# Will this change to a Trainium2 kernel pass its check?

The kernel runs 3 model parts in a row (persimmon, moonl, qwen317) on the 8 cores of one Trainium2 chip. It is written with Tile and Bass and kept as a source tree under src/, which a build step joins into one file. The check builds it, runs it in the instruction-level simulator with the race detector on, and compares the outputs with a reference. The source before the change passes.

## The change

~~~diff
--- a/src/ending.py
+++ b/src/ending.py
@@ -1,6 +1,5 @@
 from src.common.warm import keep
 from src.moonl import middle, mlp, tail
-from src.moonl import plan as moonl_plan
 from src.moonl.config import HIDDEN_BLOCKS, WIDTH
 from src.qwen317 import attend, enter, finish, prepare, project
 from src.qwen317 import plan as qwen317_plan
@@ -25,23 +24,22 @@
         for i, fill in enumerate(left):
             fill(m.banks[2 + i % 2])()
         keep(job, m.banks[7], 10)
-        arrived = gate_up.blocks(0, range(1))
+        gate_up.blocks(0, range(1))
         own = middle.flip(job, 1, normed, m.banks[4:6])
         middle.split_tokens(job, normed)
     x.gather(m.group1[:], own[:])
-    with job.section():
-        moonl_plan.load_down(job, [arrived])
-        qwen317_plan.load_weights(job, [arrived])
     with job.section():
         gate_up.blocks(0, range(1, 3))
         normed = middle.norm_rows(job, middle.sum_rows(job, 2, m.ring(4, 5, 6, 7)))
         gated = gate_up.blocks(0, range(3, HIDDEN_BLOCKS))
         job.result([m.group0], [gated])
-        gated = gate_up.blocks(1, range(HIDDEN_BLOCKS))
+        arrived = gate_up.blocks(1, range(1))
+        gated = gate_up.blocks(1, range(1, HIDDEN_BLOCKS))
         job.result([m.group1], [gated])
         own = middle.flip(job, 2, normed, m.banks[4:6])
         enter.selections(job)
         prepare.tables(job)
+        qwen317_plan.load_weights(job, [arrived])
     x.gather(m.group2[:], own[:])
     x.stack_rows(m.splits[:].rearrange("p j n -> p (j n)"), m.split_rows[16:32].rearrange("p j n -> p (j n)"))
     down(4, 0, 1)
--- a/src/handover.py
+++ b/src/handover.py
@@ -1,5 +1,6 @@
 from src.common.attend import advance
 from src.moonl import attention, enter, project
+from src.moonl import plan as moonl_plan
 from src.moonl.config import HALVES, ORDER, WIDTH, rows
 from src.persimmon import mlp, tail
 from src.qwen317 import plan as qwen317_plan
@@ -78,5 +79,7 @@
         qwen317_plan.load_output(job, [full])
     with job.tc.If(job.rank < 1):
         x.store(job.outs[0], pages, range(len(pages)))
+    with job.section():
+        moonl_plan.load_down(job)
     return units, steps
 
--- a/src/moonl/plan.py
+++ b/src/moonl/plan.py
@@ -28,7 +28,7 @@
     put("wlift", (128, 3, 512), BF16, 69120, (4, 7))
     put("wgu", (128, 12, 1024), BF16, 73728, (5, 9))
     put("wo2", (128, 2, 1536), BF16, 98304, (5, 8))
-    put("wdn2", (128, 4, 1536), BF16, 139264, (9, 10))
+    put("wdn2", (128, 4, 1536), BF16, 139264, (8, 10))
     put("qnT", (128, 2, 5, 128), BF16, 151552, (7, 8))
     put("knT", (128, 2, 5, 128), BF16, 154112, (7, 8))
     put("hid2T", (128, 4, 5, 128), BF16, 151552, (9, 10))
@@ -101,9 +101,9 @@
         for i in range(2):
             ks = slice(6 * i, 6 * i + 6)
             job.wgu_marks.append(load(m.wgu[:, ks, 512 * j : 512 * j + 512], w[:, ks, :], after))
-def load_down(job, after):
+def load_down(job):
     m = job.mem
     job.touch(m.wdn2)
     w = job.ins["moonl_w_down"].rearrange("(k p) c -> p k c", p=128)
-    job.wdn2_marks = [job.stream.load(m.wdn2[:, k : k + 2, :], w[:, k : k + 2, :], after) for k in (0, 2)]
+    job.wdn2_marks = [job.stream.load(m.wdn2[:, k : k + 2, :], w[:, k : k + 2, :]) for k in (0, 2)]
 
--- a/src/persimmon/opening.py
+++ b/src/persimmon/opening.py
@@ -2,7 +2,7 @@
 from src.common.stream import Batch
 from src.persimmon import norm_in, plan
 from src.persimmon.qkv import project
-from src.persimmon.rotate import Rotation, clear, spread_rows
+from src.persimmon.rotate import Rotation, clear, ones, spread_rows
 from src.persimmon.rotate import tables as turn_tables
 class Opening:
     def __init__(self, job):
@@ -23,6 +23,7 @@
         plan.load_own_rows(job, 0, batches[0])
         self.own = [[b.landed()] for b in batches]
         norms.constants(job)
+        ones(job)
         job.v_marks, job.qkT_marks = [None] * 6, [None] * 6
         clear(job)
         self.entry, self.rotation, self.sets, self.full = norm_in.Entry(job), Rotation(job), {}, {}
--- a/src/persimmon/plan.py
+++ b/src/persimmon/plan.py
@@ -42,7 +42,7 @@
     put("small_rows", (1, 896), BF16, 184256, (0, 0))
     put("norm_cols16", (128, 2, 16), BF16, 179968, (0, 0))
     put("norm_cols", (128, 2, 16), F32, 180032, (0, 0))
-    put("qkv_bias", (128, 768), BF16, 195072, (0.5, 0.5))
+    put("qkv_bias", (128, 768), BF16, 186368, (0.5, 0.5))
     put("room_b", (128, 32), F32, 180416, (0, 0))
     put("normed1", (48, 2048), BF16, 173056, (0, 0))
     put("table32", (128, 608), F32, 181248, (0, 0))
@@ -62,7 +62,7 @@
     put("rows0", (48, 2048), BF16, 196608, (0, 11))
     put("rows1", (48, 2048), BF16, 200704, (0, 11))
     for t in range(6):
-        put(f"page{t}", (128, 2048), BF16, 106496 + 4096 * t if t < 4 else 139264 + 4096 * (t - 4), (7, 8))
+        put(f"page{t}", (128, 2048), BF16, 106496 + 4096 * t if t < 4 else 139264 + 4096 * (t - 4), (7, 7))
     put("table16", (128, 608), BF16, 204800, (0, 11))
     put("vec_cols", (128, 128), F32, 212032, (0, 11))
     put("bias_rows", (33, 2048), BF16, 206432, (1, 7))
--- a/src/persimmon/rotate.py
+++ b/src/persimmon/rotate.py
@@ -5,10 +5,12 @@
 Op, Act = mybir.AluOpType, mybir.ActivationFunctionType
 AX = mybir.AxisListType
 PARTS = ((slice(0, TURN), slice(TURN, 2 * TURN), -1.0), (slice(TURN, 2 * TURN), slice(0, TURN), 1.0))
+def ones(job):
+    job.touch(job.mem.ones)
+    job.ones_ready = job.V.tick(job.dve.memset(job.mem.ones[:], 1.0))
 def spread_rows(job, landed, angles_landed, banks):
     m, pe = job.mem, job.pe
     job.touch(m.ones, m.small_rows, m.qkv_bias, m.head_gain, *(b.pair for b in banks))
-    job.ones_ready = job.V.tick(job.dve.memset(m.ones[:], 1.0))
     hold(pe, job.ones_ready, landed)
     pe.matmul(banks[0].f32, m.ones[:1, :], m.small_rows[:, :512], start=True, stop=True)
     full = job.P.tick(pe.matmul(banks[1].f32[:, :384], m.ones[:1, :], m.small_rows[:, 512:], start=True, stop=True))
--- a/src/qwen317/prepare.py
+++ b/src/qwen317/prepare.py
@@ -12,6 +12,7 @@
     full = job.P.tick(last)
     dst = m.kcache[:, 2 * pair : 2 * pair + 2, :].rearrange("p b k -> p (b k)")
     def copy():
+        job.touch(m.kcache, bank.pair)
         hold(job.act if pair % 2 else job.dve, full)
         if pair % 2:
             bank.free = job.A.tick(job.act.activation(dst, bank.b16, mybir.ActivationFunctionType.Copy))
~~~

## Review

The change moves wdn2, qkv_bias and the ones memset, and shortens the phases of page0 to page5. Which files does src/ hold, and how are they laid out?

~~~text
$ wc -l src/*
     1 src/NAME
   206 src/build.py
    35 src/common/arena.py
   141 src/common/attend.py
    47 src/common/exchange.py
    30 src/common/flip.py
    26 src/common/fold.py
    42 src/common/job.py
    25 src/common/norms.py
    26 src/common/order.py
    21 src/common/products.py
    21 src/common/stream.py
    54 src/common/tables.py
     7 src/common/warm.py
    87 src/ending.py
    81 src/handover.py
     9 src/main.py
    36 src/moonl/attention.py
    12 src/moonl/config.py
    77 src/moonl/enter.py
    52 src/moonl/middle.py
    41 src/moonl/mlp.py
   108 src/moonl/plan.py
    21 src/moonl/program.py
   121 src/moonl/project.py
    16 src/moonl/tail.py
    25 src/persimmon/attention.py
     8 src/persimmon/config.py
    55 src/persimmon/middle.py
    58 src/persimmon/mlp.py
    82 src/persimmon/norm_in.py
    95 src/persimmon/opening.py
   128 src/persimmon/plan.py
   110 src/persimmon/program.py
    15 src/persimmon/qkv.py
   107 src/persimmon/rotate.py
    17 src/persimmon/tail.py
    71 src/qwen317/attend.py
     5 src/qwen317/config.py
    57 src/qwen317/enter.py
    47 src/qwen317/finish.py
    75 src/qwen317/plan.py
    41 src/qwen317/prepare.py
    35 src/qwen317/project.py
    29 src/schedule.py
  2403 total
~~~

The listing shows src/persimmon/plan.py with 128 lines. Which tiles does it place near the new qkv_bias offset 186368 and the page tiles, and with which phases?

~~~text
$ cat -n src/persimmon/plan.py | sed -n '1,80p'
1	import concourse.bass as bass
2	from src.common import attend
3	from src.common.arena import BF16, F32
4	EIGHT = ("core_a", "core_b", "hbm")
5	SHARDS = {
6	    **{f"persimmon_w_{n}": (None, EIGHT) for n in ("q", "k", "v", "up")},
7	    **{f"persimmon_b_{n}": (EIGHT,) for n in ("q", "k", "v", "up")},
8	    **{f"persimmon_w_{n}": (EIGHT, None) for n in ("o", "down")},
9	}
10	VECTORS = [f"persimmon_{n}" for n in ("g_m", "b_m", "b_up")]
11	def place(mem):
12	    put = mem.place
13	    for t in range(3):
14	        put(f"input{t}", (128, 2048), BF16, 4096 * t, (0, 0))
15	    put("first1", (128, 8, 16, 48), BF16, 12288, (0, 0))
16	    put("gathered0", (128, 8, 16, 32), BF16, 24576, (1, 4))
17	    put("gathered1", (128, 8, 16, 16), BF16, 32768, (1, 4))
18	    put("gathered2", (128, 8, 16, 48), BF16, 36864, (1, 4))
19	    put("hT", (128, 16, 768), BF16, 24576, (0, 0))
20	    for i in range(6):
21	        put(f"recv{i}", (128, 2048), BF16, 4096 * i, (1, 11))
22	    put("wqkv", (128, 3, 16, 256), BF16, 49152, (0, 0))
23	    put("wup", (128, 16, 1024), BF16, 73728, (0, 4))
24	    put("wdn0", (128, 2, 2048), BF16, 106496, (3, 6))
25	    put("wdn1", (128, 6, 2048), BF16, 114688, (0, 6))
26	    put("qz", (128, 4, 768), BF16, 106496, (0, 2))
27	    put("wo", (128, 2, 2048), BF16, 139264, (0, 2))
28	    put("kT", (128, 2, 768), BF16, 147456, (1, 2))
29	    put("v", (128, 6, 256), BF16, 153600, (0, 2))
30	    put("hidT", (128, 8, 6, 128), BF16, 139264, (3, 6))
31	    for i in range(2):
32	        put(f"qk{i}", (128, 8, 64), F32, 156672 + 2048 * i, (0, 0))
33	        put(f"turned{i}", (128, 8, 64), F32, 160768 + 2048 * i, (0, 0))
34	        put(f"squares{i}", (128, 8, 64), F32, 164864 + 2048 * i, (0, 0))
35	        put(f"crossed{i}", (128, 8, 32), F32, 168960 + 1024 * i, (0, 0))
36	        put(f"qkr{i}", (128, 512), BF16, 171008 + 1024 * i, (0, 0))
37	        put(f"qk_sums{i}", (128, 16), F32, 180288 + 64 * i, (0, 1))
38	    put("turn_a", (128, 6, 2, 64), F32, 206432, (0.5, 0.5))
39	    put("turn_b", (128, 6, 2, 32), F32, 193536, (0.5, 0.5))
40	    put("angles", (128, 2, 6, 16), BF16, 177792, (0, 0))
41	    put("head_gain", (128, 2, 64), F32, 183744, (0, 0))
42	    put("small_rows", (1, 896), BF16, 184256, (0, 0))
43	    put("norm_cols16", (128, 2, 16), BF16, 179968, (0, 0))
44	    put("norm_cols", (128, 2, 16), F32, 180032, (0, 0))
45	    put("qkv_bias", (128, 768), BF16, 195072, (0.5, 0.5))
46	    put("room_b", (128, 32), F32, 180416, (0, 0))
47	    put("normed1", (48, 2048), BF16, 173056, (0, 0))
48	    put("table32", (128, 608), F32, 181248, (0, 0))
49	    put("vec_rows", (128, 128), BF16, 186048, (0, 0))
50	    put("base0", (49, 2048), BF16, 49152, (1, 2))
51	    put("res0", (48, 2048), F32, 156672, (1, 5))
52	    put("res1", (48, 2048), F32, 164864, (1, 7))
53	    for i in range(2):
54	        put(f"relu{i}", (128, 384), F32, 151552 + 1536 * i, (3, 4))
55	    attend.place(mem, "p_", 173056, (1, 2))
56	    for i in range(3):
57	        put(f"send{i}", (128, 2048), BF16, 181248 + 4096 * i, (1, 10))
58	    put("firstT1", (128, 16, 48), BF16, 195072, (0, 0))
59	    put("flipped0", (128, 16, 32), BF16, 193536, (1, 4))
60	    put("flipped1", (128, 16, 16), BF16, 194560, (1, 4))
61	    put("flipped2", (128, 16, 48), BF16, 195072, (1, 4))
62	    put("rows0", (48, 2048), BF16, 196608, (0, 11))
63	    put("rows1", (48, 2048), BF16, 200704, (0, 11))
64	    for t in range(6):
65	        put(f"page{t}", (128, 2048), BF16, 106496 + 4096 * t if t < 4 else 139264 + 4096 * (t - 4), (7, 8))
66	    put("table16", (128, 608), BF16, 204800, (0, 11))
67	    put("vec_cols", (128, 128), F32, 212032, (0, 11))
68	    put("bias_rows", (33, 2048), BF16, 206432, (1, 7))
69	    put("ones", (33, 128), BF16, 211776, (0, 7))
70	    put("room", (128, 32), F32, 210528, (0, 11))
71	    put("room2", (128, 32), F32, 210656, (0, 11))
72	    put("eps", (128, 2), F32, 210784, (0, 11))
73	def load_tile(job, t):
74	    x = getattr(job.mem, f"input{t}")
75	    job.touch(x)
76	    job.x_marks.append(job.stream.load(x[:], job.ins["persimmon_x"][128 * t : 128 * t + 128, :]))
77	def load_norm_columns(job, batch):
78	    m, ins = job.mem, job.ins
79	    job.touch(m.norm_cols16)
80	    for j, n in enumerate(("g_a", "b_a")):
~~~

In src/persimmon/plan.py new qkv_bias is 186368 to 187904, over send1 (185344 to 189440, phase 1 on). What does touch do in the job class?

~~~text
$ cat -n src/common/job.py | sed -n '1,42p'
1	from contextlib import contextmanager
2	from src.common.arena import Arena
3	from src.common.exchange import Exchange
4	from src.common.order import Clock, hold
5	from src.common.stream import Stream
6	class Job:
7	    def __init__(self, tc, ins, outs):
8	        self.tc, self.nc, self.ins, self.outs = tc, tc.nc, ins, outs
9	        nc = tc.nc
10	        self.pe, self.dve, self.act, self.pool, self.sp = nc.tensor, nc.vector, nc.scalar, nc.gpsimd, nc.sync
11	        self.P, self.V, self.A, self.G = (Clock(tc, f"{n}_count") for n in ("pe", "dve", "act", "pool"))
12	        self.mem = Arena(nc)
13	        self.early, self.late = tc.alloc_semaphore("section_open"), tc.alloc_semaphore("section_result")
14	        self.stream = Stream(self, depth=12)
15	        self.exchange = Exchange(self)
16	        self.rank_on_act, self._rank = self.act.partition_id(), None
17	        self.done, self.results, self.sends = None, [], 0
18	    @property
19	    def rank(self):
20	        if self._rank is None:
21	            self._rank = self.sp.partition_id()
22	        return self._rank
23	    @contextmanager
24	    def section(self):
25	        self.done, self.results = {(self.early, 1): [], (self.late, 1): []}, []
26	        with self.tc.tile_critical(done=self.done):
27	            self.pe.nop().then_inc(self.early, 1)
28	            yield
29	            hold(self.pool, *self.results)
30	            self.pool.nop().then_inc(self.late, 1)
31	        self.done = None
32	    def send_rows(self):
33	        self.sends = self.sends % 3 + 1
34	        return getattr(self.mem, f"send{self.sends - 1}")
35	    def touch(self, *tensors):
36	        listed = self.done[self.early, 1]
37	        for t in tensors:
38	            if all(t.name != x.name for x in listed):
39	                listed.append(t[:])
40	    def result(self, tensors, marks):
41	        self.done[self.late, 1] += [t[:] for t in tensors]
42	        self.results += marks
~~~

touch lists under section_open, which PE increments first (src/common/job.py line 27). What order do the sections of src/handover.py run in, and where do the page tiles and load_output stand?

~~~text
$ cat -n src/handover.py | sed -n '1,80p'
1	from src.common.attend import advance
2	from src.moonl import attention, enter, project
3	from src.moonl.config import HALVES, ORDER, WIDTH, rows
4	from src.persimmon import mlp, tail
5	from src.qwen317 import plan as qwen317_plan
6	def norm_entry(job, half):
7	    m = job.mem
8	    job.tail_marks[half] = tail.rows_out(job, HALVES[half], m.ring(6, 7))[-1:]
9	    own = getattr(m, f"rows{half}")[:, :WIDTH]
10	    return enter.norm(job, slice(0, rows(half)), own, job.tail_marks[half], m.entry_normed)
11	def first_half(job, banks):
12	    m, x = job.mem, job.exchange
13	    for t in range(5):
14	        out = job.send_rows()
15	        with job.section():
16	            if t == 3:
17	                project.widen_angles(job)
18	                attention.silence_copy(job)
19	            wait = job.up_ready, *job.wdn_marks
20	            if t == 4:
21	                copies, _ = mlp.down(job, t, out, banks, wait, range(2))
22	                normed = norm_entry(job, 0)
23	                copies += mlp.down(job, t, out, banks, wait, range(2, 4))[0]
24	            else:
25	                copies, _ = mlp.down(job, t, out, banks, wait)
26	            job.result([out], copies)
27	        x.scatter(getattr(m, f"recv{t}")[:], out[:])
28	    with job.section():
29	        own, flipped = enter.flip(job, 0, m.entry_normed, normed, "moonl_g_a", m.banks[4:6])
30	    x.gather(m.tokens0[:], own[:])
31	    return own, flipped
32	def second_half(job, banks, own, flipped):
33	    m, x, out = job.mem, job.exchange, job.send_rows()
34	    projection = project.Projection(job)
35	    with job.section():
36	        ready = enter.latent(job, 0, own, flipped, m.banks[6])
37	        first, _ = mlp.down(job, 5, out, banks, (), range(2))
38	        lat = enter.flip_latent(job, 0, ready, m.banks[7])
39	        job.touch(out)
40	    x.gather(m.latent0[:], lat[:])
41	    with job.section():
42	        normed = norm_entry(job, 1)
43	        rest, lowered = mlp.down(job, 5, out, banks, (), range(2, 4))
44	        job.result([out], [*first, *rest])
45	        own, flipped = enter.flip(job, 1, m.entry_normed, normed, "moonl_g_a", m.banks[4:6])
46	    x.gather(m.tokens1[:], own[:])
47	    x.scatter(m.recv5[:], out[:])
48	    with job.section():
49	        project.turn_tables(job, m.banks[4], [lowered])
50	        ready = enter.latent(job, 1, own, flipped, m.banks[6])
51	        asked = projection.queries(0)
52	        job.result([m.tokens0], [asked])
53	        lat = enter.flip_latent(job, 1, ready, m.banks[7])
54	    x.gather(m.latent1[:], lat[:])
55	    return projection
56	def down_and_entry(job):
57	    m, x, banks = job.mem, job.exchange, job.mem.ring(0, 1, 2, 3)
58	    job.tail_marks, job.normed2_read, job.latn_read = [None, None], None, None
59	    projection = second_half(job, banks, *first_half(job, banks))
60	    units = attention.begin(job, projection.marks)
61	    steps = units.tiles(ORDER, job.send_rows)
62	    with job.section():
63	        projection.arrange(0)
64	        projection.keys_values(0)
65	        advance(steps, 2)
66	        tail.rows_out(job, (5,), m.ring(4, 5, 7))
67	    pages = tail.pages(job)
68	    x.to_first(pages)
69	    with job.section():
70	        advance(steps, 2)
71	        projection.banks, projection.swap_banks = m.ring(0, 1, 7), m.ring(4)
72	        asked = projection.queries(1)
73	        job.result([m.tokens1], [asked])
74	        projection.arrange(1)
75	        full = projection.keys_values(1)
76	        qwen317_plan.load_small(job, [asked])
77	        qwen317_plan.load_keys(job, [full])
78	        qwen317_plan.load_output(job, [full])
79	    with job.tc.If(job.rank < 1):
80	        x.store(job.outs[0], pages, range(len(pages)))
~~~

For wdn2 over hidT, load_output holds full (src/handover.py line 78), after mlp.down. How do the entry and rotation in src/persimmon/opening.py follow on each other, around the moved ones memset?

~~~text
$ cat -n src/persimmon/opening.py | sed -n '1,80p'
1	from src.common import norms, tables
2	from src.common.stream import Batch
3	from src.persimmon import norm_in, plan
4	from src.persimmon.qkv import project
5	from src.persimmon.rotate import Rotation, clear, spread_rows
6	from src.persimmon.rotate import tables as turn_tables
7	class Opening:
8	    def __init__(self, job):
9	        m = self.mem = job.mem
10	        self.job, job.x_marks, job.wqkv_marks = job, [], [[], []]
11	        batches = [Batch(job, engine, f"own_rows{half}") for half, engine in enumerate((job.sp, job.act))]
12	        columns, self.rows, self.angles = (Batch(job, job.sp, f"{n}_landed") for n in ("columns", "rows", "angles"))
13	        job.act.preload_act_table_set("natural_log_exp_and_others")
14	        plan.load_own_rows(job, 1, batches[1])
15	        plan.load_tile(job, 0)
16	        plan.load_norm_columns(job, columns)
17	        tables.load(job)
18	        plan.load_projections(job, 0)
19	        plan.load_tile(job, 1)
20	        plan.load_projections(job, 1)
21	        plan.load_tile(job, 2)
22	        plan.load_rows(job, self.rows, self.angles)
23	        plan.load_own_rows(job, 0, batches[0])
24	        self.own = [[b.landed()] for b in batches]
25	        norms.constants(job)
26	        job.v_marks, job.qkT_marks = [None] * 6, [None] * 6
27	        clear(job)
28	        self.entry, self.rotation, self.sets, self.full = norm_in.Entry(job), Rotation(job), {}, {}
29	        self.flipped = self.entry.flipped
30	        self.entry.warm(m.banks[7])
31	        self.entry.stats(0)
32	        self.entry.root(0)
33	        tables.cast(job)
34	        norm_in.columns(job, columns.landed())
35	        self.entry.norm(0)
36	        self.enter(0)
37	        measured = norm_in.measure_own(job, self.own[1])
38	        self.entry.stats(1)
39	        normed = norm_in.norm_own(job, measured)
40	        self.entry.root(1)
41	        self.entry.norm(1)
42	        self.part(0, range(0, 8))
43	        job.touch(m.firstT1)
44	        marks, _ = norm_in.flip(job, m.normed1, norm_in.ROWS, m.firstT1, normed, m.banks[4:6])
45	        job.result([m.firstT1], marks)
46	    def spread(self, vectors):
47	        tables.vectors(self.job, vectors)
48	        spread_rows(self.job, self.rows.landed(), self.angles.landed(), self.banks(2))
49	        turn_tables(self.job)
50	    def arrange(self):
51	        marks = norm_in.arrange(self.job)
52	        plan.load_weights(self.job, marks[-2:])
53	        self.flipped.update(dict.fromkeys(range(3, 6), marks))
54	    def banks(self, t):
55	        return (self.mem.banks[t], self.mem.banks[3 + t]) if t < 3 else (self.mem.banks[1], self.mem.banks[3])
56	    def part(self, t, blocks):
57	        self.full[t] = project(self.job, t, self.flipped[t], *self.banks(t), blocks)
58	    def quarter(self, t, i):
59	        self.part(t, range(4 * i, 4 * i + 4))
60	    def begin(self, t):
61	        self.sets[t] = self.rotation.begin(t, self.full[t], *self.banks(t))
62	    def measure(self, t):
63	        self.rotation.measure(self.sets[t])
64	    def finish(self, t):
65	        self.rotation.finish(self.sets[t])
66	    def flip(self, t, bank):
67	        self.rotation.flip(t, self.sets[t], self.mem.banks[bank])
68	    def enter(self, t):
69	        self.entry.flip(t, self.mem.banks[6:8])
70	    def projections(self, vectors):
71	        e = self.entry
72	        e.stats(2)
73	        self.part(0, range(8, 16))
74	        self.enter(1)
75	        self.spread(vectors)
76	        e.root(2)
77	        e.norm(2)
78	        self.begin(0)
79	        self.part(1, range(0, 8))
80	        self.enter(2)
~~~

opening.py line 48 calls spread_rows with banks(2). In src/persimmon/rotate.py, which instructions write and read qkv_bias and ones?

~~~text
$ cat -n src/persimmon/rotate.py | sed -n '1,80p'
1	from concourse import mybir
2	from src.common.norms import inverse_root
3	from src.common.order import Ring, hold
4	from src.persimmon.config import EPS, HEAD, SCALE, TILES, TURN
5	Op, Act = mybir.AluOpType, mybir.ActivationFunctionType
6	AX = mybir.AxisListType
7	PARTS = ((slice(0, TURN), slice(TURN, 2 * TURN), -1.0), (slice(TURN, 2 * TURN), slice(0, TURN), 1.0))
8	def spread_rows(job, landed, angles_landed, banks):
9	    m, pe = job.mem, job.pe
10	    job.touch(m.ones, m.small_rows, m.qkv_bias, m.head_gain, *(b.pair for b in banks))
11	    job.ones_ready = job.V.tick(job.dve.memset(m.ones[:], 1.0))
12	    hold(pe, job.ones_ready, landed)
13	    pe.matmul(banks[0].f32, m.ones[:1, :], m.small_rows[:, :512], start=True, stop=True)
14	    full = job.P.tick(pe.matmul(banks[1].f32[:, :384], m.ones[:1, :], m.small_rows[:, 512:], start=True, stop=True))
15	    hold(job.dve, full)
16	    banks[0].free = job.V.tick(job.dve.tensor_copy(m.qkv_bias[:, :512], banks[0].f32))
17	    hold(job.act, full)
18	    job.act.activation(m.qkv_bias[:, 512:], banks[1].f32[:, :256], Act.Copy)
19	    gains = m.head_gain[:].rearrange("p j e -> p (j e)")
20	    banks[1].free = job.A.tick(job.act.activation(gains, banks[1].f32[:, 256:384], Act.Copy))
21	    job.spread_marks = [banks[0].free, banks[1].free]
22	    job.angles_landed = angles_landed
23	def tables(job):
24	    m, pool, G = job.mem, job.pool, job.G
25	    job.touch(m.turn_a, m.turn_b, m.angles, m.head_gain)
26	    hold(pool, *job.spread_marks, job.angles_landed)
27	    cos, sin = m.angles[:, 0], m.angles[:, 1]
28	    for j, scale in ((0, SCALE), (1, 1.0)):
29	        every = lambda cut: m.head_gain[:, j, cut].unsqueeze(1).broadcast_to([128, TILES, cut.stop - cut.start])
30	        rest = slice(2 * TURN, HEAD)
31	        for to, other, sign in PARTS:
32	            pool.tensor_tensor(m.turn_a[:, :, j, to], cos, every(to), Op.mult)
33	            last = G.tick(pool.tensor_tensor(m.turn_b[:, :, j, to], sin, every(other), Op.mult))
34	            hold(pool, last)
35	            last = G.tick(pool.tensor_scalar(m.turn_b[:, :, j, to], m.turn_b[:, :, j, to], sign * scale, None, Op.mult))
36	        last = G.tick(pool.tensor_copy(m.turn_a[:, :, j, rest], every(rest)))
37	        if scale != 1.0:
38	            hold(pool, last)
39	            last = G.tick(pool.tensor_scalar(m.turn_a[:, :, j, :], m.turn_a[:, :, j, :], scale, None, Op.mult))
40	    job.turn_ready = last
41	def clear(job):
42	    m = job.mem
43	    job.touch(m.qz)
44	    for half in range(2):
45	        other = slice(64 - 64 * half, 128 - 64 * half)
46	        job.q_cleared = job.G.tick(job.pool.memset(m.qz[other, half::2, :], 0.0))
47	        hold(job.pool, job.q_cleared)
48	class Scratch:
49	    def __init__(self, m, i):
50	        self.qk, self.turned, self.squares = (getattr(m, f"{n}{i}") for n in ("qk", "turned", "squares"))
51	        self.crossed, self.qkr, self.sums = (getattr(m, f"{n}{i}") for n in ("crossed", "qkr", "qk_sums"))
52	        self.squared = self.reduced = self.summed = self.flipped = self.ready = None
53	class Rotation:
54	    def __init__(self, job):
55	        self.job, self.sets = job, Ring([Scratch(job.mem, i) for i in range(2)])
56	    def begin(self, t, full, qk_bank, v_bank):
57	        job, m, s = self.job, self.job.mem, self.sets.next()
58	        dve, act, pool = job.dve, job.act, job.pool
59	        job.touch(m.qkv_bias, m.v, m.turn_a, m.turn_b, qk_bank.pair, v_bank.pair)
60	        job.touch(s.qk, s.turned, s.squares, s.crossed)
61	        hold(dve, full, s.squared, s.summed, *job.spread_marks)
62	        flat = s.qk[:].rearrange("p h e -> p (h e)")
63	        qk = qk_bank.free = job.V.tick(dve.tensor_tensor(flat, qk_bank.f32, m.qkv_bias[:, :512], Op.add))
64	        hold(act, qk, s.reduced)
65	        s.squared = job.A.tick(act.activation(s.squares[:], s.qk[:], Act.Square))
66	        v_bank.free = job.V.tick(dve.tensor_tensor(m.v[:, t, :], v_bank.f32[:, :256], m.qkv_bias[:, 512:], Op.add))
67	        job.v_marks[t] = v_bank.free
68	        four = lambda ap: ap.rearrange("p (j h) e -> p j h e", j=2)
69	        spread = lambda ap: ap.unsqueeze(2).broadcast_to([128, 2, 4, ap.shape[-1]])
70	        hold(pool, qk, job.turn_ready, s.ready)
71	        turned = job.G.tick(pool.tensor_tensor(four(s.turned[:]), four(s.qk[:]), spread(m.turn_a[:, t]), Op.mult))
72	        for to, other, _ in PARTS:
73	            crossed = four(s.crossed[:, :, to])
74	            last = job.G.tick(pool.tensor_tensor(crossed, four(s.qk[:, :, other]), spread(m.turn_b[:, t, :, to]), Op.mult))
75	        hold(pool, turned, last)
76	        both = s.turned[:, :, : 2 * TURN]
77	        s.summed = job.G.tick(pool.tensor_tensor(both, both, s.crossed[:], Op.add))
78	        return s
79	    def measure(self, s):
80	        job, dve = self.job, self.job.dve
~~~

src/persimmon/rotate.py lines 8 to 14: PE writes banks 2 and 5 with holds on ones_ready and landed only. Hazards: bank 5, send1 over qkv_bias, wdn2 over phase 8. Who reads banks before, in src/persimmon/norm_in.py?

~~~text
$ cat -n src/persimmon/norm_in.py | sed -n '1,80p'
1	from concourse import mybir
2	from src.common.flip import flip_rows
3	from src.common.norms import layer_stats, part_stats
4	from src.common.order import Ring, Slot, hold
5	from src.persimmon.config import BLOCKS, EPS
6	Op, Act = mybir.AluOpType, mybir.ActivationFunctionType
7	ROWS = 48
8	ON_ACT = (2, 5, 8, 11, 14)
9	def columns(job, landed):
10	    m = job.mem
11	    job.touch(m.norm_cols16, m.norm_cols)
12	    hold(job.dve, landed)
13	    job.norm_cols_ready = job.V.tick(job.dve.tensor_copy(m.norm_cols[:], m.norm_cols16[:]))
14	def measure_own(job, arrived):
15	    m, x = job.mem, job.mem.rows1
16	    job.touch(x, m.room)
17	    hold(job.dve, *arrived)
18	    last = part_stats(job, [(i, x[:, 512 * i : 512 * i + 512]) for i in range(4)], m.room[:ROWS, :])
19	    return layer_stats(job, last, EPS, m.room[:ROWS, :])
20	def norm_own(job, measured):
21	    m, (mean, scale, ready) = job.mem, measured
22	    job.touch(m.rows1, m.normed1, m.room)
23	    hold(job.dve, ready)
24	    return job.V.tick(job.dve.tensor_scalar(m.normed1[:], m.rows1[:], mean, scale, Op.subtract, Op.mult))
25	def flip(job, src, rows, out, normed, banks, each=None):
26	    m = job.mem
27	    job.touch(src, m.norm_cols)
28	    hold(job.dve, job.norm_cols_ready)
29	    hold(job.act, job.norm_cols_ready)
30	    block = lambda k: src[:].rearrange("p (c k) -> p k c", k=BLOCKS)[:, k, :]
31	    gain, bias = (lambda k: m.norm_cols[:, 0, k : k + 1]), (lambda k: m.norm_cols[:, 1, k : k + 1])
32	    return flip_rows(job, block, rows, BLOCKS, banks, out, gain, bias, (normed, job.tables_ready), each=each)
33	class Entry:
34	    def __init__(self, job):
35	        m = job.mem
36	        self.job, self.rooms, self.tile, self.flipped = job, Ring([Slot(m.room2), Slot(m.room_b)]), {}, {}
37	    def warm(self, bank):
38	        job, x = self.job, self.job.mem.input0
39	        job.touch(x, bank.pair)
40	        hold(job.pe, job.x_marks[0])
41	        for _ in range(8):
42	            last = job.pe.matmul(bank.f32, x[:, :128], x[:, :512], start=True, stop=True)
43	        self.warmed = job.P.tick(last)
44	    def stats(self, t):
45	        job, room, x = self.job, self.rooms.next(), getattr(self.job.mem, f"input{t}")
46	        job.touch(room.t, x)
47	        hold(job.dve, job.x_marks[t], room.free)
48	        self.tile[t] = x, room, part_stats(job, [(i, x[:, 512 * i : 512 * i + 512]) for i in range(4)], room.t[:])
49	    def root(self, t):
50	        x, room, last = self.tile[t]
51	        self.job.touch(room.t)
52	        self.tile[t] = x, room, layer_stats(self.job, last, EPS, room.t[:])
53	    def norm(self, t):
54	        job, act, dve = self.job, self.job.act, self.job.dve
55	        x, room, (mean, scale, ready) = self.tile[t]
56	        job.touch(x, room.t)
57	        hold(dve, ready, self.warmed)
58	        if t == 2:
59	            shifted = job.V.tick(dve.tensor_scalar(room.t[:, 28:29], mean, scale, -1.0, Op.mult, Op.mult))
60	            hold(act, shifted)
61	            room.free = job.A.tick(act.activation(x[:], x[:], Act.Identity, bias=room.t[:, 28:29], scale=scale))
62	        else:
63	            room.free = job.V.tick(dve.tensor_scalar(x[:], x[:], mean, scale, Op.subtract, Op.mult))
64	    def flip(self, t, banks):
65	        job, (x, room, _) = self.job, self.tile[t]
66	        job.touch(job.mem.hT)
67	        out = job.mem.hT[:, :, 128 * t : 128 * t + 128]
68	        self.flipped[t] = []
69	        flip(job, x, 128, out, room.free, banks, self.flipped[t])
70	def arrange(job):
71	    m, marks = job.mem, []
72	    src = m.first1
73	    job.touch(m.hT)
74	    for k in range(BLOCKS):
75	        dst = m.hT[:, k, 384:].rearrange("p (t r i) -> p r t i", t=3, r=8)
76	        part = src[:, :, k, :].rearrange("p r (t i) -> p r t i", i=16)
77	        if k in ON_ACT:
78	            marks.append(job.A.tick(job.act.activation(dst, part, Act.Copy)))
79	        else:
80	            marks.append(job.V.tick(job.dve.tensor_copy(dst, part)))
~~~

norm_in.flip hands its banks to flip_rows. Which engine copies the banks out in src/common/flip.py, and what does PE wait for?

~~~text
$ cat -n src/common/flip.py | sed -n '1,30p'
1	from concourse import mybir
2	from src.common.order import hold
3	Op, Act = mybir.AluOpType, mybir.ActivationFunctionType
4	def flip_rows(job, block, rows, blocks, banks, out, gain, bias=None, wait=(), keep=slice(None), each=None):
5	    pe, half, marks = job.pe, (blocks + 1) // 2, []
6	    runs = lambda ap: ap.rearrange("p (j i) -> p j i", i=16)
7	    job.touch(job.mem.table16)
8	    hold(pe, *wait)
9	    for which, bank in enumerate(banks):
10	        ks = range(half) if which == 0 else range(half, blocks)
11	        job.touch(bank.pair)
12	        hold(pe, bank.free)
13	        for at, k in enumerate(ks):
14	            last = pe.transpose(bank.b16[:, rows * at : rows * at + rows], block(k), job.ident[:rows, :rows])
15	        full = job.P.tick(last)
16	        hold(job.dve if which else job.act, full)
17	        for at, k in enumerate(ks):
18	            piece, dst = runs(bank.b16[:, rows * at : rows * at + rows])[:, keep], runs(out[:, k, :])
19	            if which == 0:
20	                last = job.act.activation(dst, piece, Act.Identity, bias=bias(k) if bias else 0.0, scale=gain(k))
21	            elif bias:
22	                last = job.dve.tensor_scalar(dst, piece, gain(k), bias(k), Op.mult, Op.add)
23	            else:
24	                last = job.dve.tensor_scalar(dst, piece, gain(k), None, Op.mult)
25	            if each is not None or at == len(ks) - 1:
26	                bank.free = (job.V if which else job.A).tick(last)
27	            if each is not None:
28	                each.append(bank.free)
29	        marks.append(bank.free)
30	    return marks, full
~~~

flip_rows copies bank 5 out on DVE (src/common/flip.py lines 16 to 24); spread_rows has no hold on bank.free, and its ones_ready tick used to follow these copies. In which order do the sections of src/persimmon/program.py run, and where does the gather of firstT1 stand?

~~~text
$ cat -n src/persimmon/program.py | sed -n '1,80p'
1	from src.common.attend import advance, finish
2	from src.common.order import Ring
3	from src.common.warm import keep
4	from src.persimmon import attention, middle, mlp
5	from src.persimmon.opening import Opening
6	def opening(job, vectors):
7	    m, x, waiting = job.mem, job.exchange, []
8	    def step():
9	        done = next(steps)
10	        if done:
11	            job.result([done[1]], done[2])
12	            waiting.append(done[:2])
13	    with x.block([m.first1[:]], sends=1):
14	        with job.section():
15	            first = Opening(job)
16	        x.gather(m.first1[:], m.firstT1[:])
17	    with job.section():
18	        first.projections(vectors)
19	        steps = attention.begin(job).tiles(range(6), job.send_rows)
20	        advance(steps, 2)
21	        for t in (3, 4, 5):
22	            for i in range(4):
23	                first.quarter(t, i)
24	                step()
25	                if i == 0:
26	                    first.flip(t - 2, 7)
27	                    first.measure(t - 1)
28	                if i == 1:
29	                    first.finish(t - 1)
30	            first.begin(t)
31	        step()
32	        first.flip(4, 7)
33	        first.measure(5)
34	        step()
35	        step()
36	        first.finish(5)
37	        step()
38	        first.flip(5, 7)
39	        first.close()
40	    return first.own, steps, waiting
41	def attention_and_up(job, own, steps, waiting, begun, raised):
42	    m, x = job.mem, job.exchange
43	    received = m.numbered("recv", range(6))
44	    def sums(group, n, bank):
45	        return middle.sum_rows(job, group, own[0], Ring([m.banks[bank]]), range(n, n + 1), True)
46	    def measure(group, n, marks):
47	        return middle.measure(job, group, marks, range(n, n + 1))
48	    def tile(t):
49	        _, rows, copies = finish(steps)
50	        job.result([rows], copies)
51	        return rows
52	    for t, rows in waiting:
53	        x.scatter(received[t][:], rows[:])
54	    with job.section():
55	        rows = tile(2)
56	    x.scatter(received[2][:], rows[:])
57	    with job.section():
58	        marks = sums(0, 0, 5)
59	        for n, bank in ((1, 4), (2, 5), (3, 4)):
60	            advance(steps, 1)
61	            before, marks = marks, sums(0, n, bank)
62	            measure(0, n - 1, before)
63	        rows = tile(3)
64	    x.scatter(received[3][:], rows[:])
65	    with job.section():
66	        rooted = middle.root(job, 0, measure(0, 3, marks))
67	        first = sums(1, 0, 5)
68	        advance(steps, 1)
69	        normed = middle.norm_rows(job, 0, rooted)
70	        second = sums(1, 1, 4)
71	        advance(steps, 1)
72	        own0 = middle.flip(job, 0, normed, m.banks[0:2])
73	    x.gather(m.gathered0[:], own0[:])
74	    with job.section():
75	        measure(1, 0, first)
76	        third = sums(1, 2, 5)
77	        advance(steps, 1)
78	        measure(1, 1, second)
79	        fourth = sums(1, 3, 4)
80	        measure(1, 2, third)
~~~

The first section builds Opening, and the next runs first.projections. What touches and holds does project in src/persimmon/qkv.py set for its banks?

~~~text
$ cat -n src/persimmon/qkv.py | sed -n '1,15p'
1	from src.common.order import hold
2	from src.persimmon.config import BLOCKS, COLS
3	def project(job, t, flipped, qk_bank, v_bank, blocks=range(BLOCKS)):
4	    m, pe = job.mem, job.pe
5	    job.touch(m.hT, m.wqkv, qk_bank.pair, v_bank.pair)
6	    if blocks.start == 0:
7	        hold(pe, qk_bank.free, v_bank.free)
8	    for k in blocks:
9	        hold(pe, flipped[k])
10	        if k % 8 == 0:
11	            hold(pe, *job.wqkv_marks[k // 8])
12	        rows, first, last = m.hT[:, k, 128 * t : 128 * t + 128], k == 0, k == BLOCKS - 1
13	        pe.matmul(qk_bank.f32, rows, m.wqkv[:, 0:2, k, :], start=first, stop=last)
14	        end = pe.matmul(v_bank.f32[:, :COLS], rows, m.wqkv[:, 2, k, :], start=first, stop=last)
15	    return job.P.tick(end)
~~~

In which order do spread, begin and flip follow in the last lines of src/persimmon/opening.py?

~~~text
$ cat -n src/persimmon/opening.py | sed -n '70,95p'
70	    def projections(self, vectors):
71	        e = self.entry
72	        e.stats(2)
73	        self.part(0, range(8, 16))
74	        self.enter(1)
75	        self.spread(vectors)
76	        e.root(2)
77	        e.norm(2)
78	        self.begin(0)
79	        self.part(1, range(0, 8))
80	        self.enter(2)
81	        self.part(1, range(8, 16))
82	        self.measure(0)
83	        self.begin(1)
84	        self.finish(0)
85	        self.part(2, range(0, 16))
86	        self.arrange()
87	        self.measure(1)
88	        self.begin(2)
89	        self.finish(1)
90	        self.flip(0, 7)
91	        tables.columns(self.job, self.mem.banks[6])
92	    def close(self):
93	        plan.load_bias_rows(self.job, [self.sets[5].summed, self.sets[5].ready])
94	        plan.load_base(self.job, [self.full[5]])
95	        self.job.result([self.mem.hT], [self.full[5]])
~~~

For the split of block group 1 in the ending, what state does GateUp.blocks in src/moonl/mlp.py keep between a first range and a second, and which mark does it return?

~~~text
$ cat -n src/moonl/mlp.py | sed -n '1,41p'
1	from concourse import mybir
2	from src.common.order import Ring, Slot, hold
3	from src.common.products import partial_sums
4	from src.moonl.config import BLOCKS, GROUPS, HIDDEN_BLOCKS, HIDDEN_PLACES, WIDTH
5	Op, Act = mybir.AluOpType, mybir.ActivationFunctionType
6	class GateUp:
7	    def __init__(self, job):
8	        m = job.mem
9	        self.job, self.banks = job, m.ring(0, 1, 2, 3)
10	        self.silus = Ring([Slot(m.silu0), Slot(m.silu1)])
11	    def blocks(self, group, which):
12	        job, m, pe, act, dve = self.job, self.job.mem, self.job.pe, self.job.act, self.job.dve
13	        tokens, tiles = getattr(m, f"group{group}"), GROUPS[group]
14	        width, first = 128 * len(tiles), HIDDEN_PLACES[tiles[0]]
15	        job.touch(m.wgu, m.hid2T, tokens)
16	        hold(pe, *job.wgu_marks)
17	        for h in which:
18	            slot, fulls, banks = self.silus.next(), [], [self.banks.next() for _ in range(2)]
19	            for j, bank in enumerate(banks):
20	                job.touch(bank.pair, slot.t)
21	                hold(pe, bank.free)
22	                for k in range(BLOCKS):
23	                    w = m.wgu[:, k, 512 * j + 128 * h : 512 * j + 128 * h + 128]
24	                    last = pe.matmul(bank.f32[:, :width], w, tokens[:, :, k, :], start=k == 0, stop=k == BLOCKS - 1)
25	                fulls.append(job.P.tick(last))
26	            hold(act, fulls[0], slot.free)
27	            banks[0].free = job.A.tick(act.activation(slot.t[:, :width], banks[0].f32[:, :width], Act.Silu))
28	            hold(dve, fulls[1], banks[0].free)
29	            order = dict(r=8, t=len(tiles))
30	            out = m.hid2T[:, h, first : first + len(tiles), :].rearrange("p t (r i) -> p r t i", r=8)
31	            gate = slot.t[:, :width].rearrange("p (r t i) -> p r t i", **order)
32	            up = banks[1].f32[:, :width].rearrange("p (r t i) -> p r t i", **order)
33	            banks[1].free = slot.free = job.V.tick(dve.tensor_tensor(out, gate, up, Op.mult))
34	        self.ready = slot.free
35	        return fulls[1]
36	def down(job, tile, out, banks, wait):
37	    m = job.mem
38	    job.touch(m.hid2T, m.wdn2)
39	    rows = lambda k: m.hid2T[:, k, HIDDEN_PLACES[tile], :]
40	    weights = lambda k, cut: m.wdn2[:, k, cut]
41	    return partial_sums(job, banks, rows, HIDDEN_BLOCKS, weights, range(WIDTH // 512), out, (wait, *job.wdn2_marks))
~~~

src/moonl/mlp.py keeps its banks and slots across ranges and returns a PE mark, so the split of group 1 holds. Does bank 5 race?

## Verdict

1. The change moves the ones memset into the first section, qkv_bias off firstT1, wdn2 to the handover, and the load of the qwen317 weights behind a group 1 mark.
2. Bank 5: opening.py line 44 flips into banks 4 and 5; flip.py lines 16 to 26 copy bank 5 out on DVE. In the next section spread_rows writes bank 5 on PE (banks(2), opening.py lines 48 and 55), holding only ones_ready and landed, not bank.free. Before, the memset ticked behind those copies on DVE. Now it ticks ahead of them. PE work between uses tile 0 marks, wqkv_marks, tables_ready, norm(1) and the frees of banks 6 and 7, all set before the copies.
3. qkv_bias at 186368 to 187904 clears small_rows and vec_rows (end 186304). send1 lies over it; its first write against begin(5) was not followed, so this stays open, likely lesser.
4. wdn2 over hidT: load_output (handover.py line 78) first held full, a PE mark after mlp.down. Over page4 and page5, Tile orders the alias behind the store, likely enough.
5. The split of group 1: GateUp.blocks keeps its banks and slots across ranges, and arrived is a real PE mark, so the split holds.
6. The heaviest risk is step 2: PE overwrites bank 5 while DVE may still read it, with nothing ordering them.

Forecast: data race.

## The check

~~~text
tile_stack_persimmon_moonl_qwen317.py: 43 modules, 2246 lines
E   concourse.bass_interp.WorkerRaceCondition: Worker process crashed during simulation: 1 (exit code 1), 2 (exit code 1), 3 (exit code 1), 4 (exit code 1), 5 (exit code 1), 6 (exit code 1), 7 (exit code 1), 8 (exit code 1)
E   Worker 1 raised bass_rust.PsumBankConflict: PSUM bank conflict (core 0): PE WRITE(pair2) and the earlier DVE READ(pair2) both use PSUM bank 5, partitions 0-31, and nothing orders them: the earlier instruction is DVE instruction #39 and engine PE is only synchronized with DVE instructions through #31. Two engines may not access one 2048-byte PSUM bank within the same 32-partition quadrant at the same time, reads included and whether or not their bytes overlap (here partitions 0-127 on DVE and 0-127 on PE): the bank is one single-ported RAM per partition and the hardware does not arbitrate. On trn2 the NEFF runs to completion and NRT reports TRAINIUM_NC_ERROR_TYPE_PSUM_COLLISION (NRT_EXEC_COMPLETED_WITH_ERR, code 1004), a colliding read can return corrupted data and a colliding Activation or DVE write is mostly dropped; measured for every pairing of a PE write, an Activation read or write and a DVE read or write in one block, clean across quadrants and across banks. Order the two with a semaphore wait, or put them on different banks. (neuron-cc's scheduler fences such pairs, in a p
E   Prior Instruction I-472 : DVE TensorScalarPtr out=[dt.bfloat16@timed_kernel/firstT1_158_set+720:[[768, 128], [1, 48]]] in=[dt.bfloat16@pair2_set+1360:[[2048, 128], [1, 48]], dt.float32@timed_kernel/norm_cols_137_set+15:[[32, 128], [1, 1]], dt.float32@timed_kernel/norm_cols_137_set+31:[[32, 128], [1, 1]]] op0=AluOpType.mult reverse0=False op1=AluOpType.add reverse1=False apply_transpose=False is_tensor_scalar_addr=False is_scalar_tensor_tensor=False is_tensor_tensor_scan=False negate_second_output=False  update:S[dve_count]++1 layer=timed_kernel
E   Current Instruction I-565 :  PE Matmult out=[dt.float32@pair2_set+512:[[1024, 128], [1, 384]]] in=[dt.bfloat16@timed_kernel/small_rows_135_set+512:[[896, 1], [1, 384]], dt.bfloat16@timed_kernel/ones_173_set:[[128, 1], [1, 128]]] start_tensor_calc=True stop_tensor_calc=True tile_size=(32, 128) tile_position=(0, 0)  update:S[pe_count]++1 layer=timed_kernel
E   Prior READ AP: PhysicalAccessPattern(ap=[[2048, 128], [1, 48]], offset=1360, dtype=dt.bfloat16, dynamic_ap_info=None, memref='pair2', memsetref='pair2_set', shape_register=None, bass_ap=None)
E   Current WRITE AP: PhysicalAccessPattern(ap=[[1024, 128], [1, 384]], offset=512, dtype=dt.float32, dynamic_ap_info=None, memref='pair2', memsetref='pair2_set', shape_register=None, bass_ap=None)
E   Prior Instruction Traceback:
E     File "test_sim_stack_persimmon_moonl_qwen317.py", line 1161, in test_tile_stack_persimmon_moonl_qwen317
E       _rtest()
E     File "test_sim_stack_persimmon_moonl_qwen317.py", line 867, in test_tile_stack_persimmon_moonl_qwen317
E       _ret = tile_stack_persimmon_moonl_qwen317_kernel(tc, ins, outs)
E     File "src/main.py:9, in tile_stack_persimmon_moonl_qwen317_kernel
E       schedule__run(common_job__Job(tc, ins, outs))
E     File "src/schedule.py:23, in schedule__run
E       opened = persimmon_program__opening(job, schedule__VECTORS)
E     File "src/persimmon/program.py:15, in persimmon_program__opening
E       first = persimmon_opening__Opening(job)
E     File "src/persimmon/opening.py:45, in __init__
E       marks, _ = persimmon_norm_in__flip(job, m.normed1, persimmon_norm_in__ROWS, m.firstT1, normed, m.banks[4:6])
E     File "src/persimmon/norm_in.py:32, in persimmon_norm_in__flip
E       return common_flip__flip_rows(job, block, rows, persimmon_config__BLOCKS, banks, out, gain, bias, (normed, job.tables_ready), each=each)
E     File "src/common/flip.py:22, in common_flip__flip_rows
E       last = job.dve.tensor_scalar(dst, piece, gain(k), bias(k), common_flip__Op.mult, common_flip__Op.add)
E   Current Instruction Traceback:
E     File "test_sim_stack_persimmon_moonl_qwen317.py", line 1161, in test_tile_stack_persimmon_moonl_qwen317
E       _rtest()
E     File "test_sim_stack_persimmon_moonl_qwen317.py", line 867, in test_tile_stack_persimmon_moonl_qwen317
E       _ret = tile_stack_persimmon_moonl_qwen317_kernel(tc, ins, outs)
E     File "src/main.py:9, in tile_stack_persimmon_moonl_qwen317_kernel
E       schedule__run(common_job__Job(tc, ins, outs))
E     File "src/schedule.py:23, in schedule__run
E       opened = persimmon_program__opening(job, schedule__VECTORS)
E     File "src/persimmon/program.py:18, in persimmon_program__opening
E       first.projections(vectors)
E     File "src/persimmon/opening.py:76, in projections
E       self.spread(vectors)
E     File "src/persimmon/opening.py:49, in spread
E       persimmon_rotate__spread_rows(self.job, self.rows.landed(), self.angles.landed(), self.banks(2))
E     File "src/persimmon/rotate.py:16, in persimmon_rotate__spread_rows
E       full = job.P.tick(pe.matmul(banks[1].f32[:, :384], m.ones[:1, :], m.small_rows[:, 512:], start=True, stop=True))
E   (The other workers' errors are in this exception's `raised`, and on stderr.)
1 failed
~~~

## Finding the cause

The run reported a PSUM bank conflict on bank 5: PE is synchronized with DVE only through instruction 31, and the DVE read is number 39. How do the lines of spread_rows in the changed src/persimmon/rotate.py now stand, for the patch?

~~~text
$ cat -n src/persimmon/rotate.py | sed -n '1,26p'
1	from concourse import mybir
2	from src.common.norms import inverse_root
3	from src.common.order import Ring, hold
4	from src.persimmon.config import EPS, HEAD, SCALE, TILES, TURN
5	Op, Act = mybir.AluOpType, mybir.ActivationFunctionType
6	AX = mybir.AxisListType
7	PARTS = ((slice(0, TURN), slice(TURN, 2 * TURN), -1.0), (slice(TURN, 2 * TURN), slice(0, TURN), 1.0))
8	def ones(job):
9	    job.touch(job.mem.ones)
10	    job.ones_ready = job.V.tick(job.dve.memset(job.mem.ones[:], 1.0))
11	def spread_rows(job, landed, angles_landed, banks):
12	    m, pe = job.mem, job.pe
13	    job.touch(m.ones, m.small_rows, m.qkv_bias, m.head_gain, *(b.pair for b in banks))
14	    hold(pe, job.ones_ready, landed)
15	    pe.matmul(banks[0].f32, m.ones[:1, :], m.small_rows[:, :512], start=True, stop=True)
16	    full = job.P.tick(pe.matmul(banks[1].f32[:, :384], m.ones[:1, :], m.small_rows[:, 512:], start=True, stop=True))
17	    hold(job.dve, full)
18	    banks[0].free = job.V.tick(job.dve.tensor_copy(m.qkv_bias[:, :512], banks[0].f32))
19	    hold(job.act, full)
20	    job.act.activation(m.qkv_bias[:, 512:], banks[1].f32[:, :256], Act.Copy)
21	    gains = m.head_gain[:].rearrange("p j e -> p (j e)")
22	    banks[1].free = job.A.tick(job.act.activation(gains, banks[1].f32[:, 256:384], Act.Copy))
23	    job.spread_marks = [banks[0].free, banks[1].free]
24	    job.angles_landed = angles_landed
25	def tables(job):
26	    m, pool, G = job.mem, job.pool, job.G
~~~

The lines show that the hold at src/persimmon/rotate.py line 14 names ones_ready and landed, and no bank.free. Does a hold on the free marks of both banks there, with the early memset kept, cure the collision?

The message names PSUM bank 5: the second matmul of spread_rows (rotate.py line 16) writes it on PE while the earlier DVE tensor_scalar of flip_rows (flip.py line 22), the flip into firstT1, may still read it. PE is synchronized with DVE through instruction 31; the read is DVE instruction 39. Before the change the ones memset stood in spread_rows, behind these reads on DVE, so the wait of PE for its tick also covered them. The added call ones(job) in opening.py puts the tick ahead of the reads, so the hold at rotate.py line 14 passes before them. flip_rows stores the tick of its last read in bank.free (flip.py line 26), but spread_rows never waits for it.

~~~diff
--- a/src/persimmon/rotate.py
+++ b/src/persimmon/rotate.py
@@ -11,7 +11,7 @@
 def spread_rows(job, landed, angles_landed, banks):
     m, pe = job.mem, job.pe
     job.touch(m.ones, m.small_rows, m.qkv_bias, m.head_gain, *(b.pair for b in banks))
-    hold(pe, job.ones_ready, landed)
+    hold(pe, job.ones_ready, landed, *(b.free for b in banks))
     pe.matmul(banks[0].f32, m.ones[:1, :], m.small_rows[:, :512], start=True, stop=True)
     full = job.P.tick(pe.matmul(banks[1].f32[:, :384], m.ones[:1, :], m.small_rows[:, 512:], start=True, stop=True))
     hold(job.dve, full)
~~~

The PE write of bank 5 then waits for the last DVE read, and the memset stays early. The collision should be gone. The check likely passes; the first write of send1 over qkv_bias and the wdn2 load over the pages were not fully followed, so another failure is possible.

~~~text
tile_stack_persimmon_moonl_qwen317.py: 43 modules, 2246 lines
E   concourse.bass_interp.WorkerRaceCondition: Worker process crashed during simulation: 1 (exit code 1), 2 (exit code 1), 3 (exit code 1), 4 (exit code 1), 5 (exit code 1), 6 (exit code 1), 7 (exit code 1), 8 (exit code 1)
E   Worker 1 raised bass_rust.RaceCondition: Single-core race (core 0)
E   READ(timed_kernel/qkv_bias_138) without proper synchronization with prior op WRITE(timed_kernel/send1_156) which is Activation instruction #98, but this READ is only synchronized with Activation instructions through #97.
E   Prior Instruction I-1488 : ACT Activation wait:S[pe_count]>=71 out=[dt.bfloat16@timed_kernel/send1_156_set+512:[[2048, 128], [1, 512]]] in=[dt.float32@pair3_set+512:[[1024, 128], [1, 512]], 0, 1, 0] func=ActivationFunctionType.Copy  update:S[act_count]++1 layer=timed_kernel
E   Current Instruction I-1546 : DVE TensorTensor wait:S[act_count]>=24 out=[dt.float32@timed_kernel/qk1_125_set:[[512, 128], [1, 512]]] in=[dt.float32@pair0_set+512:[[1024, 128], [1, 512]], dt.bfloat16@timed_kernel/qkv_bias_138_set:[[768, 128], [1, 512]]] op=AluOpType.add  update:S[dve_count]++1 layer=timed_kernel
E   Prior WRITE AP: PhysicalAccessPattern(ap=[[2048, 128], [1, 512]], offset=512, dtype=dt.bfloat16, dynamic_ap_info=None, memref='timed_kernel/send1_156', memsetref='timed_kernel/send1_156_set', shape_register=None, bass_ap=None)
E   Current READ AP: PhysicalAccessPattern(ap=[[768, 128], [1, 512]], offset=0, dtype=dt.bfloat16, dynamic_ap_info=None, memref='timed_kernel/qkv_bias_138', memsetref='timed_kernel/qkv_bias_138_set', shape_register=None, bass_ap=None)
E   Shadow view of prior WRITE:295
E   Shadow view of current READ:295
E   Prior Instruction Traceback:
E     File "test_sim_stack_persimmon_moonl_qwen317.py", line 1161, in test_tile_stack_persimmon_moonl_qwen317
E       _rtest()
E     File "test_sim_stack_persimmon_moonl_qwen317.py", line 867, in test_tile_stack_persimmon_moonl_qwen317
E       _ret = tile_stack_persimmon_moonl_qwen317_kernel(tc, ins, outs)
E     File "src/main.py:9, in tile_stack_persimmon_moonl_qwen317_kernel
E       schedule__run(common_job__Job(tc, ins, outs))
E     File "src/schedule.py:23, in schedule__run
E       opened = persimmon_program__opening(job, schedule__VECTORS)
E     File "src/persimmon/program.py:24, in persimmon_program__opening
E       step()
E     File "src/persimmon/program.py:9, in step
E       done = next(steps)
E     File "src/common/attend.py:57, in tiles
E       done.append(self.output(self.out_banks))
E     File "src/common/attend.py:137, in output
E       bank.free = job.A.tick(job.act.activation(out[:, cut], bank.f32, common_attend__Act.Copy))
E   Current Instruction Traceback:
E     File "test_sim_stack_persimmon_moonl_qwen317.py", line 1161, in test_tile_stack_persimmon_moonl_qwen317
E       _rtest()
E     File "test_sim_stack_persimmon_moonl_qwen317.py", line 867, in test_tile_stack_persimmon_moonl_qwen317
E       _ret = tile_stack_persimmon_moonl_qwen317_kernel(tc, ins, outs)
E     File "src/main.py:9, in tile_stack_persimmon_moonl_qwen317_kernel
E       schedule__run(common_job__Job(tc, ins, outs))
E     File "src/schedule.py:23, in schedule__run
E       opened = persimmon_program__opening(job, schedule__VECTORS)
E     File "src/persimmon/program.py:30, in persimmon_program__opening
E       first.begin(t)
E     File "src/persimmon/opening.py:62, in begin
E       self.sets[t] = self.rotation.begin(t, self.full[t], *self.banks(t))
E     File "src/persimmon/rotate.py:65, in begin
E       qk = qk_bank.free = job.V.tick(dve.tensor_tensor(flat, qk_bank.f32, m.qkv_bias[:, :512], persimmon_rotate__Op.add))
E   caused by RuntimeError: in instruction I-1546: OpDebugInfo(OpDebugInfoData { op_name: None, tensorizer_id: None, filename: Some("tile_stack_persimmon_moonl_qwen317.py"), lineno: Some(1789), bass_funcname: Some("persimmon_rotate__Rotation.begin"), kernel_name: Some("test_tile_stack_persimmon_moonl_qwen317:timed_kernel"), 
E   (The other workers' errors are in this exception's `raised`, and on stderr.)
1 failed
~~~

The hold cured bank 5; the run now shows ACT writing send1 over qkv_bias ahead of a DVE read in Rotation.begin that is not synchronized with that write. send2 is at 189440 to 193536. When does tiles in src/common/attend.py ask for each send buffer and write it?

~~~text
$ cat -n src/common/attend.py | sed -n '1,80p'
1	from concourse import mybir
2	from src.common.arena import BF16, F32
3	from src.common.order import Ring, Slot, hold
4	Op, Act = mybir.AluOpType, mybir.ActivationFunctionType
5	AX = mybir.AxisListType
6	FIRST_FILLER = 5
7	def place(mem, prefix, at, phases):
8	    for i in range(2):
9	        mem.place(f"{prefix}probs{i}", (128, 768), BF16, at + 1536 * i, phases)
10	        mem.place(f"{prefix}probsT{i}", (128, 768), BF16, at + 3072 + 1536 * i, phases)
11	        mem.place(f"{prefix}mixT{i}", (128, 256), BF16, at + 6144 + 512 * i, phases)
12	    mem.place(f"{prefix}soft_room", (128, 8), F32, at + 7168, phases)
13	def advance(steps, n):
14	    for _ in range(n):
15	        assert next(steps) is None
16	def finish(steps):
17	    while (done := next(steps)) is None:
18	        pass
19	    return done
20	class Unit:
21	    def __init__(self, tile, head):
22	        self.tile, self.head, self.keys = tile, head, 128 * (tile + 1)
23	class Attention:
24	    def __init__(self, job, view):
25	        m = job.mem
26	        self.job, self.view = job, view
27	        self.score_banks = Ring([m.banks[0:2], m.banks[2:4]])
28	        self.flip_banks, self.mix_bank = m.ring(4, 5), m.banks[6]
29	        self.out_banks, self.late_banks, self.fill_banks = m.ring(7), m.ring(7, 0, 1, 2, 3), m.ring(1, 3)
30	        pair = lambda name: Ring([Slot(getattr(m, f"{view.prefix}{name}{i}")) for i in range(2)])
31	        self.probs, self.flips, self.mixes = pair("probs"), pair("probsT"), pair("mixT")
32	        self.room = getattr(m, f"{view.prefix}soft_room")
33	        self.rooms = Ring([self.room[:, 2 * i : 2 * i + 2] for i in range(4)])
34	        self.chunks, self.copies, self.fillers = [], [], []
35	    def tiles(self, tiles, send):
36	        units = [Unit(t, h) for t in tiles for h in range(self.view.heads)]
37	        n = len(units)
38	        last, filled = self.view.maximum_last, None
39	        for i in range(-2, n + 1):
40	            copy, filled = filled, None
41	            if self.fillers and i >= FIRST_FILLER:
42	                filled = self.fillers.pop(0)(self.fill_banks.next())
43	            if i + 2 < n:
44	                self.scores(units[i + 2])
45	            if 0 <= i + 1 < n and not last:
46	                self.soften(units[i + 1])
47	            done = [self.output(self.out_banks)] if len(self.chunks) > 1 and self.view.chunks_a_step > 1 else []
48	            if 0 <= i < n:
49	                self.flip(units[i])
50	            if i >= 1:
51	                self.mix(units[i - 1])
52	            if 0 <= i + 1 < n and last:
53	                self.soften(units[i + 1])
54	            if copy:
55	                copy()
56	            if self.chunks:
57	                done.append(self.output(self.out_banks))
58	            if i >= 1 and units[i - 1].head == self.view.heads - 1:
59	                self.collect(units[i - 1], send())
60	            if filled and i == n:
61	                filled()
62	            yield done[-1] if done else None
63	        while self.chunks:
64	            yield self.output(self.late_banks)
65	    def scores(self, u):
66	        job, pe = self.job, self.job.pe
67	        banks = self.score_banks.next()
68	        u.pair, u.banks = banks[0].pair, banks if u.keys > 512 else banks[:1]
69	        job.touch(u.pair, job.mem.table16, *self.view.operands[0])
70	        hold(pe, *(b.free for b in u.banks), *self.view.score_marks(u.tile))
71	        for start in range(0, u.keys, 512):
72	            stop = min(start + 512, u.keys)
73	            terms = self.view.score_terms(u.head, u.tile, slice(start, stop))
74	            for j, (q, k) in enumerate(terms):
75	                ends = stop < u.keys and j == len(terms) - 1
76	                pe.matmul(u.pair[:, start:stop], q, k, start=j == 0, stop=ends)
77	        u.scored = job.P.tick(pe.matmul(u.pair[:, u.keys - 128 : u.keys], job.ident, job.causal, start=False, stop=True))
78	    def soften(self, u):
79	        job = self.job
80	        u.probs, room = self.probs.next(), self.rooms.next()
~~~

Which placements in src/common have an offset from 180000 to 199999, next to a possible place for qkv_bias on the bytes of send2?

~~~text
$ grep -rnE '(18|19)[0-9]{4}\b|mem\.place|put\(' src/common
src/common/attend.py:9:        mem.place(f"{prefix}probs{i}", (128, 768), BF16, at + 1536 * i, phases)
src/common/attend.py:10:        mem.place(f"{prefix}probsT{i}", (128, 768), BF16, at + 3072 + 1536 * i, phases)
src/common/attend.py:11:        mem.place(f"{prefix}mixT{i}", (128, 256), BF16, at + 6144 + 512 * i, phases)
src/common/attend.py:12:    mem.place(f"{prefix}soft_room", (128, 8), F32, at + 7168, phases)
src/common/attend.py:47:            done = [self.output(self.out_banks)] if len(self.chunks) > 1 and self.view.chunks_a_step > 1 else []
src/common/attend.py:57:                done.append(self.output(self.out_banks))
src/common/attend.py:64:            yield self.output(self.late_banks)
src/common/attend.py:123:    def output(self, banks):
~~~

Where do the output writes of src/common/attend.py stand after line 80?

~~~text
$ cat -n src/common/attend.py | sed -n '81,141p'
81	        top, u.total = room[:, 0:1], room[:, 1:2]
82	        job.touch(u.pair, self.room, u.probs.t)
83	        u.p, s = u.probs.t[:, : u.keys], u.pair[:, : u.keys]
84	        hold(job.dve, u.scored)
85	        maxed = job.V.tick(job.dve.tensor_reduce(top, s, AX.X, Op.max, negate=True))
86	        hold(job.act, maxed, u.probs.free)
87	        u.exped = job.A.tick(job.act.activation(u.p, s, Act.Exp, bias=top, accum_out=u.total))
88	        for bank in u.banks:
89	            bank.free = u.exped
90	    def flip(self, u):
91	        job, dve, pe = self.job, self.job.dve, self.job.pe
92	        hold(dve, u.exped)
93	        inverted = job.V.tick(dve.reciprocal(u.total, u.total))
94	        hold(dve, inverted)
95	        ready = job.V.tick(dve.tensor_scalar(u.p, u.p, u.total, None, Op.mult))
96	        u.bank = self.flip_banks.next()
97	        job.touch(u.bank.pair, self.room, u.probs.t, job.mem.table16)
98	        hold(pe, ready, u.bank.free)
99	        for k in range(u.tile + 1):
100	            cut = slice(128 * k, 128 * k + 128)
101	            last = pe.transpose(u.bank.b16[:, cut], u.p[:, cut], job.ident)
102	        u.probs.free = u.turned = job.P.tick(last)
103	    def mix(self, u):
104	        job, pe, view = self.job, self.job.pe, self.view
105	        u.flips = self.flips.next()
106	        job.touch(u.flips.t, self.mix_bank.pair, u.bank.pair, *view.operands[1])
107	        hold(job.dve, u.turned, u.flips.free)
108	        u.bank.free = job.V.tick(job.dve.tensor_copy(u.flips.t[:, : u.keys], u.bank.b16[:, : u.keys]))
109	        hold(pe, u.bank.free, *view.value_marks(u.tile))
110	        if u.head == 0:
111	            hold(pe, self.mix_bank.free)
112	        rows, cols = view.mix_place(u.head)
113	        for k in range(u.tile + 1):
114	            flipped = u.flips.t[:, 128 * k : 128 * k + 128]
115	            last = pe.matmul(self.mix_bank.f32[rows, cols], view.values(u.head, k), flipped, start=k == 0, stop=k == u.tile)
116	        u.flips.free = u.mixed = job.P.tick(last)
117	    def collect(self, u, out):
118	        job, slot = self.job, self.mixes.next()
119	        job.touch(slot.t, self.mix_bank.pair)
120	        hold(job.act, u.mixed, slot.free)
121	        self.mix_bank.free = job.A.tick(job.act.activation(slot.t[:], self.mix_bank.f32[:, :256], Act.Copy))
122	        self.chunks = [(u.tile, slot, self.mix_bank.free, out, n) for n in range(self.view.chunks)]
123	    def output(self, banks):
124	        job, pe, view = self.job, self.job.pe, self.view
125	        tile, slot, mixed, out, n = self.chunks.pop(0)
126	        bank, cut = banks.next(), slice(512 * n, 512 * n + 512)
127	        job.touch(bank.pair, slot.t, out, *view.operands[2])
128	        hold(pe, mixed, bank.free, *view.out_marks)
129	        for k in range(2):
130	            last = pe.matmul(bank.f32, slot.t[:, 128 * k : 128 * k + 128], view.out_weights(k, cut), start=k == 0, stop=k == 1)
131	        slot.free = self.read = job.P.tick(last)
132	        if (banks is self.late_banks or view.dve_copies) and n % 2:
133	            hold(job.dve, slot.free)
134	            bank.free = job.V.tick(job.dve.tensor_copy(out[:, cut], bank.f32))
135	        else:
136	            hold(job.act, slot.free)
137	            bank.free = job.A.tick(job.act.activation(out[:, cut], bank.f32, Act.Copy))
138	        self.copies.append(bank.free)
139	        if n == view.chunks - 1:
140	            copies, self.copies = self.copies, []
141	            return tile, out, copies
~~~

tiles writes an output chunk on the steps after collect, through ACT or DVE; collect waits on ACT for a PE mark whose mix waited for DVE. How many heads, chunks and chunks in a step has the view in src/persimmon/attention.py, which set when send2 is first written?

~~~text
$ cat -n src/persimmon/attention.py | sed -n '1,25p'
1	from src.common.attend import Attention
2	from src.persimmon.config import HEAD, HEADS
3	class View:
4	    prefix, heads, chunks, chunks_a_step = "p_", HEADS, 4, 1
5	    dve_copies = False
6	    maximum_last = False
7	    def __init__(self, job):
8	        self.job, self.mem = job, job.mem
9	        self.operands = [job.mem.qz, job.mem.kT], [job.mem.v], [job.mem.wo]
10	        self.out_marks = job.wo_marks
11	    def score_marks(self, tile):
12	        return [self.job.q_cleared, *self.job.qkT_marks[: tile + 1]]
13	    def score_terms(self, head, tile, keys):
14	        return [(self.mem.qz[:, head, 128 * tile : 128 * tile + 128], self.mem.kT[:, head // 2, keys])]
15	    def value_marks(self, tile):
16	        return self.job.v_marks[: tile + 1]
17	    def values(self, head, block):
18	        return self.mem.v[:, block, HEAD * head : HEAD * head + HEAD]
19	    def mix_place(self, head):
20	        start = HEAD * (head % 2)
21	        return slice(start, start + HEAD), slice(128 * (head // 2), 128 * (head // 2) + 128)
22	    def out_weights(self, block, cut):
23	        return self.mem.wo[:, block, cut]
24	def begin(job):
25	    return Attention(job, View(job))
~~~

The view takes its heads from HEADS. Which value has the head count in src/persimmon/config.py?

~~~text
$ cat -n src/persimmon/config.py | sed -n '1,8p'
1	TOKENS, TILES, WIDTH, BLOCKS = 768, 6, 2048, 16
2	HEADS, HEAD, TURN = 4, 64, 16
3	COLS = HEADS * HEAD
4	HIDDEN, HIDDEN_BLOCKS = 1024, 8
5	HALVES = ((0, 1, 2), (3, 4, 5))
6	GROUPS = ((0, 1), (2,), (3, 4, 5))
7	EPS = 1e-5
8	SCALE = 0.125
~~~

The view has 4 heads, 4 chunks and 1 chunk a step, so tile 1 reaches send1 before begin(5), while send2 starts after the loop in src/persimmon/program.py. Does qkv_bias at 189440, at the start of send2 and clear of firstT1, end the race?

The message names an ACT write of send1 (attend.py line 137), then a DVE read of qkv_bias in Rotation.begin (rotate.py line 65). The change put qkv_bias at 186368 to 187904, inside send1 (185344 to 189440); its phase 0.5 hides that attention starts in the same section. With 4 heads and one chunk a step, collect of tile t falls at i = 4t + 4. The two advances use i = -2 and -1, the twelve steps of the loop in program.py i = 0 to 11. Tile 1 is written from i = 9, before begin(5), so the bias is lost. Tile 2 reaches send2 at i = 13, after begin(5). There ACT waits in collect for u.mixed of i = 12, whose PE mix waits for a DVE copy issued behind both reads of begin(5).

~~~diff
--- a/src/persimmon/plan.py
+++ b/src/persimmon/plan.py
@@ -42,7 +42,7 @@
     put("small_rows", (1, 896), BF16, 184256, (0, 0))
     put("norm_cols16", (128, 2, 16), BF16, 179968, (0, 0))
     put("norm_cols", (128, 2, 16), F32, 180032, (0, 0))
-    put("qkv_bias", (128, 768), BF16, 186368, (0.5, 0.5))
+    put("qkv_bias", (128, 768), BF16, 189440, (0.5, 0.5))
     put("room_b", (128, 32), F32, 180416, (0, 0))
     put("normed1", (48, 2048), BF16, 173056, (0, 0))
     put("table32", (128, 608), F32, 181248, (0, 0))
~~~

The tile then shares bytes with send2, and the first write of send2 is ordered behind the last read of the bias through DVE, PE and ACT. The race should be gone, and firstT1 stays free of it. The check likely passes, unless the later wdn2 loads still hide a hazard.

~~~text
tile_stack_persimmon_moonl_qwen317.py: 43 modules, 2246 lines
Relative error of output 0 in the simulator: 3.856e-03
Relative error of output 1 in the simulator: 5.331e-03
Relative error of output 2 in the simulator: 5.058e-03
1 passed
~~~

The fix was run again with one part left out at a time (lines of the changed kernel):
- src/persimmon/plan.py:45: needed; without it: E   concourse.bass_interp.WorkerRaceCondition: Worker process crashed during simulation: 1 (exit code 1), 2 (exit code 1), 3 (exit code 1), 4 (exit code 1), 5 (exit code 1), 6 (exit code 1), 7 (exit c
- src/persimmon/rotate.py:14: needed; without it: E   concourse.bass_interp.WorkerRaceCondition: Worker process crashed during simulation: 1 (exit code 1), 2 (exit code 1), 3 (exit code 1), 4 (exit code 1), 5 (exit code 1), 6 (exit code 1), 7 (exit c

## Why

The change fails in two places. In src/persimmon/opening.py it puts the memset of ones, with its tick ones_ready, ahead of the DVE reads of PSUM bank 5 that fill firstT1. In spread_rows PE waited for that tick but for no bank.free, and the first run reported PsumBankConflict on bank 5. With bank.free held, the next run reported RaceCondition: qkv_bias lay on bytes of send1, which ACT writes ahead of the read in begin(5). With qkv_bias at 189440, on send2, the check passed; leaving out either edit failed it again.

The first try left the send1 overlap unfollowed, after the review had called it likely lesser; tile 1 goes to send1 from step i = 9, ahead of begin(5).

PE's wait on a DVE tick protected bank 5 where the tick came behind the reads, and failed where it came ahead.

Read before the verdict: src/persimmon/plan.py:1-80, src/common/job.py:1-42, src/handover.py:1-80, src/persimmon/opening.py:1-80, src/persimmon/rotate.py:1-80, src/persimmon/norm_in.py:1-80, src/common/flip.py:1-30, src/persimmon/program.py:1-80, src/persimmon/qkv.py:1-15, src/persimmon/opening.py:70-95, src/moonl/mlp.py:1-41.
